# Will this change to a Trainium2 kernel pass its check?

The kernel runs 3 model parts in a row (lintf, moonenc, read2) on the 8 cores of one Trainium2 chip. It is written with Tile and Bass and kept as a source tree under src/, which a build step joins into one file. The check builds it, runs it in the instruction-level simulator with the race detector on, and compares the outputs with a reference. The source before the change passes.

## The change

~~~diff
--- a/src/lintf/layer.py
+++ b/src/lintf/layer.py
@@ -41,7 +41,7 @@
     with exchange.open_(k, 2, t.part[1]) as cc:
         send_tiles(k, cc, t.part[1], t.yq)
 def total(k, t):
-    other.total(k, t)
+    return other.Total(k, t)
 def keep_rows(k, t):
     rows = k.nc.dram_tensor("y0_mine", [96, 1024], BF)
     for y0, cols in zip(t.y0, (slice(0, FIRST), slice(FIRST, WIDTH))):
--- a/src/lintf/rest.py
+++ b/src/lintf/rest.py
@@ -1,5 +1,5 @@
 from src.common.arena import PSUM
-from src.common.core import counts, touch, whole
+from src.common.core import counts
 from src.common.products import product
 from src.lintf import finish
 from src.lintf.config import FIRST, HALF, TILES
@@ -27,15 +27,18 @@
         done[(k.e3, self.count)] = [t.hidT, t.w_dn, *(t.yq[i] for i in sorted(tiles)), *(k.banks[b] for b in BANKS)]
         if self.x is not None:
             done[(k.e1, 1)] = [self.x, t.y0[0]]
-def total(k, t):
-    done = {}
-    with k.tc.tile_critical(name="lintf_rest", done=done):
-        touch(k.nc.vector, t.y0[1])
+class Total:
+    def __init__(self, k, t):
+        self.k, self.t = k, t
+    def fill(self):
         for h in range(2):
-            finish.total(k, t, 1, h, BANKS[h]).then_inc(k.mm, 1)
-            k.nc.vector.wait_ge(k.mm, h + 1)
-            finish.add(k, t, 1, h, BANKS[h]).then_inc(k.mm_d, 1)
-        counts(done, (k.mm, 2))
-        done[(k.mm_d, 2)] = [t.y0[1], t.part[1], t.res, k.const.ones, k.const.b_mdown, k.const.ident, *(k.banks[b] for b in BANKS)]
-        whole(done)
+            finish.total(self.k, self.t, 1, h, BANKS[h]).then_inc(self.k.e0, 1)
+    def after(self):
+        for h in range(2):
+            self.k.nc.vector.wait_ge(self.k.e0, h + 1)
+            finish.add(self.k, self.t, 1, h, BANKS[h]).then_inc(self.k.e1, 1)
+    def end(self, done):
+        k, t = self.k, self.t
+        counts(done, (k.e0, 2))
+        done[(k.e1, 2)] = [t.y0[1], t.part[1], t.res, k.const.ones, k.const.b_mdown, k.const.ident, *(k.banks[b] for b in BANKS)]
 
--- a/src/moonenc/layer.py
+++ b/src/moonenc/layer.py
@@ -10,11 +10,19 @@
         enter.run(k, t, l, rows, beside)
         gain = exchange.scatter(cc, 0, t.got[:HEAD], t.out[:], "R e S n t -> S e R n t")
         exchange.arrived(cc, 0, gain, t.got)
-def attend_and_share(k, t, l, idle):
+def attend_and_share(k, t, l, idle, between=None):
+    if between:
+        attend.run(k, t, l, idle)
+        between()
+        with exchange.open_(k, 1, t.mixA) as cc:
+            share(k, t, cc)
+        return
     with exchange.open_(k, 1, t.mixA) as cc:
         attend.run(k, t, l, idle)
-        gain = exchange.scatter(cc, 0, t.mixA[:], t.mixT[:], "R e S t -> S e R t")
-        exchange.arrived(cc, 0, gain, t.mixA)
+        share(k, t, cc)
+def share(k, t, cc):
+    gain = exchange.scatter(cc, 0, t.mixA[:], t.mixT[:], "R e S t -> S e R t")
+    exchange.arrived(cc, 0, gain, t.mixA)
 def finish(k, t, l, idle, beside=None):
     tail.run(k, t, l, idle, beside)
 def round_rows(k, t):
--- a/src/read2/gate.py
+++ b/src/read2/gate.py
@@ -1,21 +1,22 @@
 from src.common.arena import PSUM
-from src.common import constants, flips, warm
+from src.common import constants, flips
 from src.common.core import Act, Alu, counts, touch, whole
 from src.common.products import product
 from src.read2 import roots
 from src.read2.config import HID, KT, rows_of
 class Fold:
-    def __init__(self, k, t):
-        self.k, self.t = k, t
-    def fill(self):
-        warm.inline(self.k, PSUM["idle"], 13)
+    def __init__(self, k, t, other):
+        self.k, self.t, self.other = k, t, other
+        self.fill = other.fill
     def after(self):
         k, t, gain = self.k, self.t, constants.column(self.k, "read2_g_m")
+        self.other.after()
         for kk in range(KT):
             n, w = rows_of(kk), t.w_gu[:, kk].rearrange("p j n -> p (j n)")
             put = k.nc.vector.tensor_scalar(w[:n], w[:n], gain[:n, kk:kk + 1], None, op0=Alu.mult)
         put.then_inc(k.e3, 1)
     def end(self, done):
+        self.other.end(done)
         done[(self.k.e3, 1)] = [self.t.w_gu, self.k.const.cols]
 def hidden(k, t):
     nc, ps = k.nc, k.banks[PSUM["read.gate"]]
--- a/src/read2/layer.py
+++ b/src/read2/layer.py
@@ -1,8 +1,8 @@
 from src.common import exchange
 from src.common.core import BF
 from src.read2 import enter, gate, gather, merge, readout
-def fold(k, t):
-    return gate.Fold(k, t)
+def fold(k, t, other):
+    return gate.Fold(k, t, other)
 def clear(k, t):
     merge.clear(k, t)
 def enter_and_share(k, t, x):
--- a/src/schedule.py
+++ b/src/schedule.py
@@ -45,14 +45,11 @@
     n = weights.run("load_table0", n, moonenc_plan.qkvo_loads(mt, ins, 1) + dn1 + tables[:2], pace=4)
     moonenc.enter_and_share(k, mt, 1, mt.x)
     table.run(k, rt, 0)
-    moonenc.attend_and_share(k, mt, 1, 4)
+    moonenc.attend_and_share(k, mt, 1, 4, lambda: lintf.share_rest(k, lt))
     table.run(k, rt, 1)
-    n = weights.run("load_read", n, read2_plan.mlp_loads(rt, ins), pace=5)
-    moonenc.finish(k, mt, 1, 0, read2.fold(k, rt))
-    lintf.share_rest(k, lt)
-    n = weights.run("load_table5", n, tables[5:])
+    n = weights.run("load_read", n, read2_plan.mlp_loads(rt, ins) + tables[5:], pace=5)
+    moonenc.finish(k, mt, 1, 0, read2.fold(k, rt, lintf.total(k, lt)))
     read2.enter_and_share(k, rt, mt.x)
-    lintf.total(k, lt)
     y0 = lintf.keep_rows(k, lt)
     read2.clear(k, rt)
     moonenc.round_rows(k, mt)
~~~

## Review

The diff moves lintf.share_rest between attend.run and the exchange of moonenc layer 1, and puts the adds of lintf.total into the filler of moonenc.finish. This look at src/schedule.py asks which calls stand before and after the moved ones, and which loads and exchanges they now pass.

~~~text
$ cat -n src/schedule.py | sed -n '1,75p'
1	from src.common import constants, core, norms, own, stream
2	from src.lintf import fold
3	from src.lintf import layer as lintf
4	from src.lintf import plan as lintf_plan
5	from src.moonenc import layer as moonenc
6	from src.moonenc import plan as moonenc_plan
7	from src.read2 import layer as read2
8	from src.read2 import plan as read2_plan
9	from src.read2 import table
10	def run(tc, ins, outs):
11	    k = core.Core(tc)
12	    k.const, k.norm, k.own = constants.place(k), norms.place(k), own.place(k)
13	    lt, mt, rt = lintf_plan.place(k), moonenc_plan.place(k), read2_plan.place(k)
14	    with tc.manual_schedule():
15	        program(k, lt, mt, rt, ins, outs)
16	    k.close()
17	def program(k, lt, mt, rt, ins, outs):
18	    weights = stream.Stream(k)
19	    tables = read2_plan.table_loads(rt, ins)
20	    n = weights.run("load_first", 0, lintf_plan.first_loads(lt, ins), queues=lintf_plan.FIRST_QUEUES)
21	    norms.prepare(k)
22	    constants.prepare(k)
23	    fold.selectors(k, lt)
24	    own.prepare(k)
25	    small = constants.late_loads(k.const, ins) + moonenc_plan.angle_loads(mt, ins)
26	    n = weights.run("load_lintf", n, lintf_plan.later_loads(lt, ins) + moonenc_plan.qkvo_loads(mt, ins, 0) + small)
27	    lintf.attend_and_share(k, lt)
28	    constants.turn_late(k)
29	    lintf.fold_up(k, lt, 5)
30	    lintf.project_and_share(k, lt)
31	    moonenc.heads(k, mt)
32	    moonenc.tables(k, mt)
33	    (up0, dn0), (up1, dn1) = (moonenc_plan.mlp_loads(mt, ins, l) for l in range(2))
34	    n = weights.run("load_moon0", n, up0 + dn0 + tables[2:3], pace=1)
35	    lintf.expand_and_share(k, lt, 10)
36	    table.run(k, rt, 2)
37	    lintf.finish(k, lt)
38	    n = weights.run("load_table3", n, tables[3:5], pace=2)
39	    moonenc.enter_and_share(k, mt, 0, lt.y0[0], lintf.rest(k, lt, 0, mt.x))
40	    table.run(k, rt, 3)
41	    n = weights.run("load_moon1", n, up1, pace=3)
42	    moonenc.attend_and_share(k, mt, 0, 4)
43	    table.run(k, rt, 4)
44	    moonenc.finish(k, mt, 0, 0, lintf.rest(k, lt, 6))
45	    n = weights.run("load_table0", n, moonenc_plan.qkvo_loads(mt, ins, 1) + dn1 + tables[:2], pace=4)
46	    moonenc.enter_and_share(k, mt, 1, mt.x)
47	    table.run(k, rt, 0)
48	    moonenc.attend_and_share(k, mt, 1, 4)
49	    table.run(k, rt, 1)
50	    n = weights.run("load_read", n, read2_plan.mlp_loads(rt, ins), pace=5)
51	    moonenc.finish(k, mt, 1, 0, read2.fold(k, rt))
52	    lintf.share_rest(k, lt)
53	    n = weights.run("load_table5", n, tables[5:])
54	    read2.enter_and_share(k, rt, mt.x)
55	    lintf.total(k, lt)
56	    y0 = lintf.keep_rows(k, lt)
57	    read2.clear(k, rt)
58	    moonenc.round_rows(k, mt)
59	    read2.gate_and_share(k, rt)
60	    table.run(k, rt, 5)
61	    read2.sum_and_share(k, rt)
62	    halves = [(y0[:, 512 * c:512 * c + 512], outs[0][:, 512 * c:512 * c + 512]) for c in range(2)]
63	    read2.read_and_share(k, rt, halves, (mt.y1[:], outs[1]), 7)
64	    read2.finish(k, rt, outs[2], 30)
~~~

src/schedule.py lines 48 to 55 show share_rest after finish and total after read2.enter_and_share before the change. The diff gives Total the methods fill, after and end; this grep asks where those are called.

~~~text
$ grep -rnE 'beside|\.fill\(|\.after\(|\.end\(|def (fill|after|end|run)\(' src
src/schedule.py:10:def run(tc, ins, outs):
src/common/stream.py:7:    def run(self, name, first, loads, pace=0, queues=(0,)):
src/common/exchange.py:40:    beside = view(room, other[0])
src/common/exchange.py:41:    arrived(cc, first + 1, gather(cc, first + 1, beside, other[0], "R p n -> S R p n"), room)
src/common/exchange.py:44:    store_rows(k, beside, other[1])
src/moonenc/norm.py:5:def run(k, t, x, gain, l, flipped, left_a, left_d, idle, beside=None):
src/moonenc/norm.py:11:    if beside:
src/moonenc/norm.py:12:        beside.fill()
src/moonenc/norm.py:26:    if beside:
src/moonenc/norm.py:27:        beside.after()
src/moonenc/tail.py:5:def run(k, t, l, idle, beside=None):
src/moonenc/tail.py:13:        mlp.run(k, t, l, beside)
src/moonenc/tail.py:20:        if beside:
src/moonenc/tail.py:21:            beside.end(done)
src/moonenc/layer.py:8:def enter_and_share(k, t, l, rows, beside=None):
src/moonenc/layer.py:10:        enter.run(k, t, l, rows, beside)
src/moonenc/layer.py:18:def finish(k, t, l, idle, beside=None):
src/moonenc/layer.py:19:    tail.run(k, t, l, idle, beside)
src/moonenc/mlp.py:19:def run(k, t, l, beside):
src/moonenc/mlp.py:21:    norm.run(k, t, t.x[:], "moonenc_g_m", l, 0, 0, 0, 13, beside)
src/moonenc/enter.py:52:def run(k, t, l, rows, beside=None):
src/moonenc/enter.py:58:        norm.run(k, t, rows[:, :WIDTH], "moonenc_g_a", l, 0, 0, 0, 12, beside)
src/moonenc/enter.py:80:        if beside:
src/moonenc/enter.py:81:            beside.end(done)
src/moonenc/outproj.py:6:def run(k, t, l):
src/moonenc/attend.py:4:def run(k, t, l, idle):
src/read2/readout.py:98:def run(k, t, idle):
src/read2/roots.py:7:def run(k, t, bank):
src/read2/merge.py:33:def run(k, t, idle):
src/read2/gate.py:10:    def fill(self):
src/read2/gate.py:12:    def after(self):
src/read2/gate.py:18:    def end(self, done):
src/read2/gate.py:56:def run(k, t):
src/read2/enter.py:5:def run(k, t, x):
src/read2/table.py:24:def run(k, t, q):
src/read2/gather.py:2:def run(k, t):
src/lintf/mlp.py:34:def run(k, t, idle):
src/lintf/rest.py:10:    def fill(self):
src/lintf/rest.py:20:    def after(self):
src/lintf/rest.py:23:    def end(self, done):
(42 lines in all)
~~~

The grep answers that src/moonenc/norm.py lines 12 and 27 call fill and after, and src/moonenc/tail.py line 21 calls end; it did not cover the semaphores e0, e1, e3, mm or mm_d. This look at norm.py asks which increments and waits stand around the two calls.

~~~text
$ cat -n src/moonenc/norm.py | sed -n '1,50p'
1	from src.common.arena import PSUM
2	from src.common import constants, flips, norms, warm
3	from src.moonenc.config import EPS, KP, KT, OWN
4	BANKS = PSUM["moon.norm"]
5	def run(k, t, x, gain, l, flipped, left_a, left_d, idle, beside=None):
6	    nc = k.nc
7	    gains = constants.column(k, gain, 4 * l)
8	    norms.stats(k, 0, x, OWN, EPS)
9	    norms.shift(k, 0, OWN)
10	    norms.scale(k, 0, t.h[:], x, OWN, nc.vector)
11	    if beside:
12	        beside.fill()
13	    else:
14	        warm.inline(k, PSUM["idle"], idle)
15	    nc.tensor.wait_ge(k.scaled, 1)
16	    for g in range(2):
17	        nc.tensor.wait_ge((k.flip_a, k.flip_d)[g], (left_a, left_d)[g])
18	        blocks = [t.h[:, n::KT] for n in (2 * g, 2 * g + 1)]
19	        flips.flip(k, BANKS[g], blocks, OWN).then_inc(k.flip, 1)
20	        engine = (nc.scalar, nc.vector)[g]
21	        engine.wait_ge(k.flip, flipped + g + 1)
22	        for j in range(2):
23	            n = 2 * g + j
24	            put = flips.gain_out(engine, t.hT[:KP, n, :], k.half(BANKS[g])[:KP, j * OWN:(j + 1) * OWN], gains[:KP, n:n + 1])
25	        put.then_inc((k.flip_a, k.flip_d)[g], 1)
26	    if beside:
27	        beside.after()
28	def ready(k, left_a, left_d):
29	    k.nc.tensor.wait_ge(k.flip_a, left_a + 1)
30	    k.nc.tensor.wait_ge(k.flip_d, left_d + 1)
~~~

norm.py shows that fill runs before the tensor wait on k.scaled at line 15 and that after runs behind the flip copies at line 27, so the place of Total is settled. This look at src/moonenc/mlp.py, which calls norm.run at line 21, asks which semaphores and banks the same block uses after that.

~~~text
$ cat -n src/moonenc/mlp.py | sed -n '1,60p'
1	from src.common.arena import PSUM
2	from src.common.core import Act, Alu
3	from src.common.products import product
4	from src.moonenc import norm
5	from src.moonenc.config import GROUPS, KP, KT, OWN, WIDTH
6	from src.moonenc.plan import weight
7	def up(k, t, l, g):
8	    w, (first, last) = weight(t, "w_up", l), GROUPS[g]
9	    for m in range(first, last):
10	        rows = [KP] * (KT - 1) + [KP + 1]
11	        steps = [(w[:rows[kk], kk, 128 * m:128 * m + 128], t.hT[:rows[kk], kk, :]) for kk in range(KT)]
12	        put = product(k, k.banks[PSUM["moon.up"][g]][:, OWN * (m - first):OWN * (m - first + 1)], steps)
13	    put.then_inc(k.mm, 1)
14	def gelu(k, t, g):
15	    first, last = GROUPS[g]
16	    k.nc.scalar.wait_ge(k.mm, 2 + g)
17	    k.nc.scalar.activation(t.gT[:, first:last, :].rearrange("p m t -> p (m t)"), k.banks[PSUM["moon.up"][g]][:, :OWN * (last - first)],
18	                           Act.Gelu_apprx_tanh).then_inc(k.mm_a, 1)
19	def run(k, t, l, beside):
20	    nc = k.nc
21	    norm.run(k, t, t.x[:], "moonenc_g_m", l, 0, 0, 0, 13, beside)
22	    norm.ready(k, 0, 0)
23	    nc.scalar.preload_act_table(Act.Gelu_apprx_tanh)
24	    for g in range(3):
25	        up(k, t, l, g)
26	        gelu(k, t, g)
27	    nc.scalar.preload_act_table(Act.Exp)
28	    out, w = k.banks[PSUM["moon.down"]][:OWN, :WIDTH], weight(t, "w_dn", l)
29	    nc.tensor.matmul(out, k.const.ones[:1, :OWN], weight(t, "b_dn", l)[:], start=True, stop=False)
30	    for g, (first, last) in enumerate(GROUPS):
31	        nc.tensor.wait_ge(k.mm_a, g + 1)
32	        for m in range(first, last):
33	            put = nc.tensor.matmul(out, t.gT[:, m, :], w[:, m, :], start=False, stop=m == 12)
34	    put.then_inc(k.mm, 1)
35	    nc.vector.wait_ge(k.mm, 5)
36	    nc.vector.tensor_tensor(t.x[:], out, t.x[:], op=Alu.add).then_inc(k.mm_d, 1)
~~~

mlp.py uses mm, mm_a and mm_d, with banks moon.up and moon.down; Total counts e0 and e1. Open hazards: Total's bank pair lying on moon banks, e0, e1 or e3 stirred elsewhere, and load_read overwriting lintf tiles before share_rest or Total. As both files import PSUM from src.common.arena, this look asks which banks are shared.

~~~text
$ cat -n src/common/arena.py | sed -n '1,75p'
1	from concourse import mybir
2	BF, F32 = mybir.dt.bfloat16, mybir.dt.float32
3	SIZE = {BF: 2, F32: 4}
4	REGIONS = {
5	    "const": (0, 6400),
6	    "mail": (6400, 3392),
7	    "moon": (9792, 66560),
8	    "table": (76352, 55296),
9	    "flip": (131648, 55296),
10	    "live": (186944, 25888),
11	}
12	TOTAL = 212832
13	BANKS, PAIRED = 8, 4
14	PSUM = {
15	    "lintf.flip": (0, 1),
16	    "lintf.sums": (5, 6, 7, 5),
17	    "lintf.qkv": (2, 3), "lintf.heads": 5,
18	    "lintf.rows": 4,
19	    "lintf.scores": 6, "lintf.state": 7,
20	    "lintf.mix": (0, 1, 0),
21	    "lintf.project": (0, 1), "lintf.norm2": (2, 3),
22	    "lintf.up": (0, 1, 2, 3, 4, 5, 6, 7), "lintf.down": (0, 1, 2, 3),
23	    "lintf.finish": 0, "lintf.rest": (1, 6),
24	    "moon.angles": 5, "moon.norm": (7, 5), "moon.k_q": (0, 2), "moon.v": (4, 5), "moon.heads": (3, 6),
25	    "moon.scores": (0, 1),
26	    "moon.rows": 4, "moon.by_token": 7, "moon.weights": (5, 6),
27	    "moon.mix": (7, 0, 2),
28	    "moon.project": 0, "moon.up": (1, 2, 3), "moon.down": 4,
29	    "read.enter": 0, "read.gate": 0, "read.roots": (1, 5), "read.hid": 2, "read.down": (3, 4),
30	    "read.logits": (0, 1, 2, 3), "read.flip": (4, 5), "read.out": (6, 7), "read.merge": (0, 4),
31	    "table": (0, 1, 2, 3),
32	    "idle": 6,
33	}
34	class Arena:
35	    def __init__(self, nc):
36	        self.nc, self.base, self.placed = nc, -(-nc.sbuf_base // 32) * 32, {}
37	        self.slab = nc.sbuf_tensor("slab", [128, TOTAL // 4], F32)
38	        self.slab.__enter__()
39	    def close(self):
40	        self.slab.__exit__(None, None, None)
41	    def place(self, name, region, at, shape, dtype):
42	        first, size = REGIONS[region]
43	        need = SIZE[dtype]
44	        for n in shape[1:]:
45	            need *= n
46	        assert at % 32 == 0 and at + need <= size, f"{name}: {at} + {need} bytes in {region} ({size})"
47	        assert name not in self.placed, name
48	        self.placed[name] = self.nc.alloc_sbuf_tensor_at(name, list(shape), dtype, offset=self.base + first + at)
49	        return self.placed[name]
50	    def place_all(self, prefix, rows):
51	        out = type(prefix, (), {})()
52	        for name, region, at, shape, dtype in rows:
53	            setattr(out, name, self.place(f"{prefix}_{name}", region, at, shape, dtype))
54	        return out
~~~

arena.py lines 23 and 28 answer that lintf.rest is (1, 6) and moon.up (1, 2, 3), so bank 1 is in both; moon.norm is (7, 5). The e0, e1, e3 hazard and the load_read hazard stay open. This look at src/lintf/rest.py asks whether BANKS is that pair, and how the old filler orders its reads against moon.up.

~~~text
$ cat -n src/lintf/rest.py | sed -n '1,45p'
1	from src.common.arena import PSUM
2	from src.common.core import counts, touch, whole
3	from src.common.products import product
4	from src.lintf import finish
5	from src.lintf.config import FIRST, HALF, TILES
6	BANKS = PSUM["lintf.rest"]
7	class Groups:
8	    def __init__(self, k, t, first, x=None):
9	        self.k, self.t, self.first, self.x, self.count = k, t, first, x, TILES
10	    def fill(self):
11	        k, t = self.k, self.t
12	        for m in range(self.count):
13	            i, h = divmod(self.first + m, 2)
14	            bank, cols = k.banks[BANKS[m % 2]][:, :HALF], slice(FIRST + HALF * h, FIRST + HALF * h + HALF)
15	            if m >= 2:
16	                k.nc.tensor.wait_ge(k.e3, m - 1)
17	            product(k, bank, [(t.hidT[:, kk, i, :], t.w_dn[:, kk, cols]) for kk in range(4)]).then_inc(k.e2, 1)
18	            k.nc.scalar.wait_ge(k.e2, m + 1)
19	            k.nc.scalar.copy(t.yq[i][:, HALF * h:HALF * h + HALF], bank).then_inc(k.e3, 1)
20	    def after(self):
21	        if self.x is not None:
22	            self.k.nc.scalar.copy(self.x[:], self.t.y0[0][:]).then_inc(self.k.e1, 1)
23	    def end(self, done):
24	        k, t = self.k, self.t
25	        counts(done, (k.e2, self.count))
26	        tiles = {(self.first + m) // 2 for m in range(self.count)}
27	        done[(k.e3, self.count)] = [t.hidT, t.w_dn, *(t.yq[i] for i in sorted(tiles)), *(k.banks[b] for b in BANKS)]
28	        if self.x is not None:
29	            done[(k.e1, 1)] = [self.x, t.y0[0]]
30	def total(k, t):
31	    done = {}
32	    with k.tc.tile_critical(name="lintf_rest", done=done):
33	        touch(k.nc.vector, t.y0[1])
34	        for h in range(2):
35	            finish.total(k, t, 1, h, BANKS[h]).then_inc(k.mm, 1)
36	            k.nc.vector.wait_ge(k.mm, h + 1)
37	            finish.add(k, t, 1, h, BANKS[h]).then_inc(k.mm_d, 1)
38	        counts(done, (k.mm, 2))
39	        done[(k.mm_d, 2)] = [t.y0[1], t.part[1], t.res, k.const.ones, k.const.b_mdown, k.const.ident, *(k.banks[b] for b in BANKS)]
40	        whole(done)
~~~

rest.py answers that BANKS is (1, 6); the old filler's bank 1 readers are scalar copies at line 19 of fill, ahead of norm.py line 25, while Total's adds come after it. rest.py line 4 imports src/lintf/finish.py. This look asks which engine and banks finish.total and finish.add write and read, and on which tiles.

~~~text
$ cat -n src/lintf/finish.py | sed -n '1,50p'
1	from src.common.arena import PSUM
2	from src.common.core import Alu, counts, touch, whole
3	from src.common.products import product, row_of_ones
4	from src.lintf.config import FIRST, HALF, OWN
5	BANK = PSUM["lintf.finish"]
6	def columns(c, h):
7	    if c == 0:
8	        return slice(0, FIRST), slice(0, FIRST)
9	    return slice(FIRST + HALF * h, FIRST + HALF * h + HALF), slice(HALF * h, HALF * h + HALF)
10	def total(k, t, c, h, bank):
11	    cols, mine = columns(c, h)
12	    parts = [(k.const.ident[:OWN, :OWN], t.part[c][:, r, mine]) for r in range(8)]
13	    return product(k, k.banks[bank][:OWN, :mine.stop - mine.start], [row_of_ones(k, OWN, k.const.b_mdown[:, cols]), *parts])
14	def add(k, t, c, h, bank):
15	    cols, mine = columns(c, h)
16	    return k.nc.vector.tensor_tensor(t.y0[c][:, mine], k.banks[bank][:OWN, :mine.stop - mine.start], t.res[:, cols], op=Alu.add)
17	def first(k, t):
18	    done = {}
19	    with k.tc.tile_critical(name="lintf_finish", done=done):
20	        touch(k.nc.vector, t.y0[0])
21	        total(k, t, 0, 0, BANK).then_inc(k.mm, 1)
22	        k.nc.tensor.nop().then_inc(k.pace, 1)
23	        k.nc.vector.wait_ge(k.mm, 1)
24	        add(k, t, 0, 0, BANK).then_inc(k.mm_d, 1)
25	        counts(done, (k.mm, 1))
26	        done[(k.mm_d, 1)] = [t.y0[0], t.part[0], t.res, k.const.ones, k.const.b_mdown, k.const.ident, k.banks[BANK]]
27	        whole(done)
~~~

finish.py answers that total is a product into the given bank, with OWN rows and t.part operands, and that add at line 16 is a vector read of that bank. Tile ownership and e0, e1, e3 in the enclosing block are open. This look at src/moonenc/tail.py, which calls mlp.run and end, asks what that block lists and which mm count.

~~~text
$ cat -n src/moonenc/tail.py | sed -n '1,40p'
1	from src.common import norms, warm
2	from src.common.core import counts, touch, whole
3	from src.moonenc import mlp, outproj
4	from src.moonenc.plan import weight
5	def run(k, t, l, idle, beside=None):
6	    done, c, b = {}, k.const, k.banks
7	    with k.tc.tile_critical(name=f"moon_tail{l}", done=done):
8	        touch(k.nc.vector, t.x, t.h, t.hT)
9	        touch(k.nc.scalar, t.hT, t.gT)
10	        touch(k.nc.gpsimd, k.norm.root)
11	        warm.inline(k, 4, idle)
12	        outproj.run(k, t, l)
13	        mlp.run(k, t, l, beside)
14	        more = norms.finish(k, done, 1)
15	        counts(done, (k.flip, 2), (k.flip_a, 1), (k.flip_d, 1), (k.mm, 5), (k.mm_a, 3))
16	        done[(k.mm, 1)] = [weight(t, "w_o", l)]
17	        done[(k.mm_d, 2)] = [
18	            t.x, t.h, t.hT, t.mixA, t.gT, *(weight(t, n, l) for n in ("w_up", "w_dn", "b_dn")), c.ident, c.late_f, c.ones, *b, *more,
19	        ]
20	        if beside:
21	            beside.end(done)
22	        whole(done)
~~~

tail.py line 17 lists every bank under mm_d 2, so banks are handed over as a block, not within it; mm counts 5. Open: e0, e1 and e3 use, and the touch of y0[1] that the diff drops. This grep asks where touch, counts, whole and the e semaphores are defined and used.

~~~text
$ grep -rnE '\be[0-3]\b|def (touch|counts|whole)|"e[0-3]"|tile_critical\(' src
src/common/core.py:13:    "e0", "e1", "e2", "e3",
src/common/core.py:30:def counts(done, *pairs):
src/common/core.py:33:def whole(done):
src/common/core.py:37:def touch(engine, *tensors):
src/common/stream.py:9:        with k.tc.tile_critical(name=name, done=done):
src/moonenc/tail.py:7:    with k.tc.tile_critical(name=f"moon_tail{l}", done=done):
src/moonenc/weigh.py:9:    k.nc.tensor.wait_ge(k.e1, 2)
src/moonenc/weigh.py:19:    k.nc.tensor.wait_ge(k.e1, 1)
src/moonenc/enter.py:54:    with k.tc.tile_critical(name=f"moon_enter{l}", done=done):
src/moonenc/scores.py:6:    k.nc.vector.tensor_copy(t.qB[:HEAD].rearrange("p (r t) -> p r t", r=8), t.got[:HEAD, :, 1, :]).then_inc(k.e0, 1)
src/moonenc/scores.py:9:        k.nc.gpsimd.tensor_copy(dst[:HEAD].rearrange("p (r t) -> p r t", r=8), t.got[:HEAD, :, n, :]).then_inc(k.e1, 1)
src/moonenc/scores.py:11:    k.nc.tensor.wait_ge(k.e0, 1)
src/moonenc/prepare.py:8:    with k.tc.tile_critical(name="moon_tables", done=done):
src/moonenc/prepare.py:13:        nc.gpsimd.memset(t.hT[96:, 3, :], 1.0).then_inc(k.e0, 1)
src/moonenc/prepare.py:14:        nc.gpsimd.wait_ge(k.e0, 1)
src/moonenc/prepare.py:16:            nc.gpsimd.memset(t.got[rows, :, 0, :], 0.0).then_inc(k.e0, 1)
src/moonenc/prepare.py:19:        done[(k.e0, 3)] = [t.hT, t.got]
src/moonenc/prepare.py:23:    with k.tc.tile_critical(name="moon_heads", done=done):
src/moonenc/prepare.py:24:        nc.gpsimd.memset(t.V[:, :, HEAD:HEAD + 1], 1.0).then_inc(k.e0, 1)
src/moonenc/prepare.py:25:        nc.gpsimd.wait_ge(k.e0, 1)
src/moonenc/prepare.py:27:            nc.gpsimd.memset(rows[32:64, :], 0.0).then_inc(k.e0, 1)
src/moonenc/prepare.py:28:            nc.gpsimd.wait_ge(k.e0, 2 if rows is t.qB else 4)
src/moonenc/prepare.py:29:            nc.gpsimd.memset(rows[64:, :], 0.0).then_inc(k.e0, 1)
src/moonenc/prepare.py:30:        nc.gpsimd.wait_ge(k.e0, 5)
src/moonenc/prepare.py:31:        nc.gpsimd.memset(t.kB[MAX_ROW:MAX_ROW + 1, :], 1.0).then_inc(k.e0, 1)
src/moonenc/prepare.py:32:        done[(k.e0, 6)] = [t.V, t.kB, t.qB]
src/moonenc/attend.py:6:    with k.tc.tile_critical(name=f"moon_attend{l}", done=done):
src/moonenc/attend.py:45:    counts(done, (k.e0, 1), (k.e1, 2), (k.score, 6), (k.score_d, 6), (k.low, 6), (k.flip, 4), (k.flip_d, 6), (k.mm, weigh.COUNT), (k.exp, weigh.COUNT),
src/read2/readout.py:11:    nc.vector.tensor_copy(t.xK[:].rearrange("p k (r a) -> p k r a", r=8), t.hA[:].rearrange("p r k a -> p k r a")).then_inc(k.e3, 1)
src/read2/readout.py:14:        nc.vector.tensor_scalar(t.hf[:, kk, :], t.xK[:, kk, :], gain[:, kk:kk + 1], None, op0=Alu.mult).then_inc(k.e3, 1)
src/read2/readout.py:18:    put.then_inc(k.e3, 1)
src/read2/readout.py:26:            k.nc.tensor.wait_ge(k.e3, 2 + kk)
src/read2/readout.py:29:        k.nc.tensor.wait_ge(k.e3, 6)
src/read2/readout.py:44:    softmax.weights(k, t.alpha[:, c:c + 1], t.neg[:, c - 1:c], -1.0, t.neg[:, c:c + 1]).then_inc(k.e0, 1)
src/read2/readout.py:78:        nc.vector.wait_ge(k.e0, c)
src/read2/readout.py:100:    with k.tc.tile_critical(name="read_out", done=done):
src/read2/readout.py:151:    counts(done, (k.e3, 6), (k.score, 12), (k.score_d, 12), (k.low, 4), (k.e0, 3), (k.exp, 12), (k.flip, 12), (k.flip_d, 12), (k.pv, 12))
src/read2/merge.py:8:    with k.tc.tile_critical(name="read_clear", done=done):
src/read2/merge.py:12:        k.nc.gpsimd.memset(t.stA[:], 1.0).then_inc(k.e0, 1)
src/read2/merge.py:13:        done[(k.e0, 1)] = [*t.oA, t.stA, t.hf]
(110 lines in all)
~~~

The grep named src/common/core.py lines 13, 30, 33 and 37, and printed 40 of 110 lines, so it does not settle the complete use of e0 or e1. This look at core.py asks what touch, counts and whole do.

~~~text
$ cat -n src/common/core.py | sed -n '1,60p'
1	from concourse import mybir
2	from src.common import arena
3	BF, F32 = mybir.dt.bfloat16, mybir.dt.float32
4	Act, Alu, AX = mybir.ActivationFunctionType, mybir.AluOpType, mybir.AxisListType
5	EVENTS = (
6	    "stat", "rsq", "shift", "scaled",
7	    "flip", "flip_a", "flip_d",
8	    "mm", "mm_a", "mm_d",
9	    "low", "exp", "top",
10	    "val", "val_a",
11	    "score", "score_a", "score_d",
12	    "pv", "pv_d", "pv_a",
13	    "e0", "e1", "e2", "e3",
14	)
15	class Core:
16	    def __init__(self, tc):
17	        self.tc, self.nc = tc, tc.nc
18	        nc = self.nc
19	        self.arena = arena.Arena(nc)
20	        self.pairs = [nc.alloc_psum_tensor(f"pair{b}", [128, 1024], F32) for b in range(arena.PAIRED // 2)]
21	        single = [nc.alloc_psum_tensor(f"bank{b}", [128, 512], F32) for b in range(arena.PAIRED, arena.BANKS)]
22	        self.banks = [pair[:, 512 * h:512 * h + 512] for pair in self.pairs for h in range(2)] + [one[:] for one in single]
23	        for name in EVENTS:
24	            setattr(self, name, tc.alloc_semaphore(name))
25	        self.pace = tc.alloc_semaphore("pace")
26	    def half(self, b):
27	        return self.banks[b].bitcast(BF)
28	    def close(self):
29	        self.arena.close()
30	def counts(done, *pairs):
31	    for event, count in pairs:
32	        done.setdefault((event, count), [])
33	def whole(done):
34	    for event, tensors in done.items():
35	        handles = {str(one.name): one for one in (getattr(t, "tensor", t) for t in tensors)}
36	        done[event] = [one[:] for one in handles.values()]
37	def touch(engine, *tensors):
38	    engine.clobber_nop([engine.lower_ap(getattr(t, "tensor", t)[:]) for t in tensors])
~~~

core.py shows that touch is a clobber nop on whole tensors, counts registers targets and whole widens to whole tensors; whether dropping it for y0[1] matters is not shown. The load_read hazard on part[1], res, y0[1] and yq is open. arena.place takes a region and offset, so this grep asks where those tiles and the read2 loads lie.

~~~text
$ grep -rnE '\(f?"(part|res|yq|y0|mixA|mixT|got|w_gu|w_d|w_down|b_|t?able|tab|hidT)[^"]*", *"|"(flip|live|mail)", *[0-9A-Za-z]' src
src/common/constants.py:22:        ("b_o", "const", 1728, (1, 1024), BF),
src/common/constants.py:23:        ("b_mdown", "const", 3776, (1, 1024), BF),
src/common/constants.py:61:    return loads + [bias_row(ins, t, row) for row in ("b_o", "b_mdown")]
src/common/own.py:5:    return k.arena.place("own", "flip", 45056, (128, TILES * (OWN + PART)), BF)
src/moonenc/plan.py:10:            (f"w_dn{l}", "moon", at + 13312, (128, 13, 416), BF),
src/moonenc/plan.py:11:            (f"b_dn{l}", "moon", at + 24128, (1, 416), BF),
src/moonenc/plan.py:14:        ("pT", "live", 0, (128, 4608), BF),
src/moonenc/plan.py:15:        ("turn", "live", 0, (96, 4, 8, 16, 2), F32),
src/moonenc/plan.py:16:        ("out", "live", 4096, (52, 8, 3, 96), BF),
src/moonenc/plan.py:17:        ("vB", "live", 4608, (52, 768), BF),
src/moonenc/plan.py:18:        ("gT", "live", 0, (128, 13, 96), BF),
src/moonenc/plan.py:19:        ("got", "live", 17952, (128, 8, 3, 96), BF),
src/moonenc/plan.py:20:        ("kB", "flip", 51200, (128, 768), BF),
src/moonenc/plan.py:21:        ("qB", "flip", 52736, (128, 768), BF),
src/moonenc/plan.py:22:        ("V", "flip", 54304, (128, 6, 53), BF),
src/moonenc/plan.py:23:        ("mix", "live", 9216, (128, 6, 52), BF),
src/moonenc/plan.py:24:        ("mixT", "live", 9856, (52, 8, 96), BF),
src/moonenc/plan.py:25:        ("hd_k", "live", 9216, (96, 8, 52), BF),
src/moonenc/plan.py:26:        ("hd_q", "live", 10048, (96, 8, 52), BF),
src/moonenc/plan.py:27:        ("mixA", "live", 11392, (52, 8, 96), BF),
src/moonenc/plan.py:28:        ("h", "live", 12928, (96, 416), BF),
src/moonenc/plan.py:29:        ("hT", "live", 24896, (128, 4, 96), BF),
src/moonenc/plan.py:30:        ("x", "live", 22848, (96, 416), F32),
src/moonenc/plan.py:31:        ("nm", "live", 24512, (128, 6), BF),
src/moonenc/plan.py:32:        ("inv", "live", 24544, (128, 6), F32),
src/moonenc/plan.py:33:        ("tab", "live", 24576, (96, 2, 16, 2), F32),
src/moonenc/plan.py:34:        ("raw", "live", 22848, (128, 6, 2, 16), BF),
src/moonenc/plan.py:35:        ("y1", "live", 12928, (96, 416), BF),
src/read2/plan.py:5:        *((f"tab{q}", "table", 9216 * q, (128, 8, 576), BF) for q in range(PAIRS)),
src/read2/plan.py:6:        *((f"wide{q}", "flip", 9216 * q, (128, 4, 1024), BF) for q in range(PAIRS)),
src/read2/plan.py:7:        *((f"last{q}", "flip", 9216 * q + 8192, (128, 512), BF) for q in range(PAIRS)),
src/read2/plan.py:11:        ("o", "mail", 0, (128, 576), BF),
src/read2/plan.py:12:        ("st", "mail", 1152, (128, 2), F32),
src/read2/plan.py:14:        ("w_gu", "moon", 16640, (128, 5, 2, 192), BF),
src/read2/plan.py:15:        ("w_dn", "moon", 20480, (96, 2, 640), BF),
src/read2/plan.py:19:        ("hidT", "moon", 25472, (96, 2, 128), BF),
src/read2/plan.py:20:        ("xT", "mail", 1664, (128, 5, 16), BF),
src/read2/plan.py:21:        ("xA", "mail", 1856, (128, 8, 5, 16), BF),
src/read2/plan.py:24:        ("yT", "mail", 0, (128, 8, 5, 16), BF),
src/read2/plan.py:27:        ("zT", "mail", 1664, (128, 5, 16), BF),
(63 lines in all)
~~~

The grep shows read2's tab tiles at table offsets by pair, w_gu and w_dn in moon, and mixA in live; its list stopped before any lintf tile. By schedule.py line 4 the lintf rows belong to src/lintf/plan.py. This look asks where y0, res, part and yq lie against the loads.

~~~text
$ cat -n src/lintf/plan.py | sed -n '1,70p'
1	from src.common.core import BF, F32
2	def place(k):
3	    t = k.arena.place_all("lintf", [
4	        *((f"x{i}", "table", 2048 * i, (128, 1024), BF) for i in range(6)),
5	        ("xT", "table", 12288, (128, 8, 768), BF),
6	        *((f"w_{n}", "table", 24576 + 2048 * j, (128, 8, 128), BF) for j, n in enumerate("qkv")),
7	        ("high", "table", 30720, (6, 384), BF),
8	        ("pairs", "table", 31488, (6, 384), BF),
9	        ("rows", "table", 32256, (6, 6, 128), BF),
10	        ("six", "table", 33792, (128, 6, 6), BF),
11	        ("b6", "table", 33888, (128, 8, 6), BF),
12	        ("sel", "table", 34016, (128, 12), BF), ("low", "table", 34048, (6, 1), F32), ("one", "table", 34080, (128, 1), F32),
13	        ("e", "table", 39936, (128, 3, 256), F32),
14	        ("w_g", "table", 43008, (128, 8, 3, 128), BF),
15	        ("qk", "table", 33792 + 320, (128, 3, 384), BF),
16	        ("g_row", "table", 36864, (1, 1024), BF), ("b_row", "table", 50688, (1, 1024), BF), ("b_qkv", "table", 52736, (1, 384), BF),
17	        ("state", "table", 53504, (128, 2, 65), BF),
18	        ("g_cols", "const", 1440, (128, 8), F32),
19	        ("w_o", "flip", 0, (128, 8, 1024), BF),
20	        ("w_up", "flip", 16384, (128, 8, 512), BF),
21	        ("b_up", "flip", 54272, (128, 4), F32),
22	        ("w_dn", "moon", 54912, (128, 4, 1024), BF),
23	        *((f"h2A{c}", "flip", 32768 + 3072 * c, (128, 8, 2, 96), BF) for c in range(4)),
24	        ("hidT", "table", 0, (128, 4, 6, 128), BF),
25	        ("part0", "flip", 0, (96, 8, 416), BF), ("part1", "moon", 0, (96, 8, 608), BF),
26	        ("sT", "live", 0, (128, 6, 2, 256), BF),
27	        ("qkT", "live", 6144, (128, 3, 768), BF),
28	        *((f"yp{i}", "live", 2048 * i, (128, 416), BF) for i in range(6)),
29	        *((f"yq{i}", "table", 46080 + 1216 * i, (128, 608), BF) for i in range(6)),
30	        ("va", "flip", 51200, (128, 6, 2, 65), BF),
31	        ("mix", "live", 13856, (128, 6, 128), BF),
32	        ("mixT", "mail", 0, (128, 8, 6, 16), BF),
33	        ("mixA", "mail", 1856, (128, 8, 96), BF),
34	        ("res", "live", 13856, (96, 1024), F32),
35	        *((f"h2T{c}", "mail", 384 * c, (128, 2, 96), BF) for c in range(4)),
36	        ("h2", "live", 19616, (96, 1024), BF),
37	        ("y0_0", "mail", 0, (96, 416), BF), ("y0_1", "moon", 9984, (96, 608), BF),
38	    ])
39	    t.x = [getattr(t, f"x{i}") for i in range(6)]
40	    t.w = [t.w_q, t.w_k, t.w_v]
41	    t.y0 = [t.y0_0, t.y0_1]
42	    t.h2A, t.h2T = [t.h2A0, t.h2A1, t.h2A2, t.h2A3], [t.h2T0, t.h2T1, t.h2T2, t.h2T3]
43	    t.yp, t.yq = ([getattr(t, f"{name}{i}") for i in range(6)] for name in ("yp", "yq"))
44	    t.part = [t.part0, t.part1]
45	    return t
46	def first_loads(t, ins):
47	    rows = [(t.g_row, t.g_row[:], ins["lintf_g_a"].rearrange("(o n) -> o n", o=1)), (t.b_row, t.b_row[:], ins["lintf_b_a"].rearrange("(o n) -> o n", o=1))]
48	    x = [(t.x[i], t.x[i][:], ins["lintf_x"][128 * i:128 * i + 128, :]) for i in range(6)]
49	    w = [(t.w[j], t.w[j][:], ins["lintf_w_" + n].rearrange("(p k) n -> p k n", p=128)) for j, n in enumerate("qkv")]
50	    own = [(t.b_qkv, t.b_qkv[:, 128 * j:128 * j + 128], ins["lintf_b_" + n].rearrange("(o n) -> o n", o=1)) for j, n in enumerate("qkv")]
51	    return [*rows, w[0], w[1], w[2], x[1], x[0], *own, *x[2:]]
52	FIRST_QUEUES = (0, 1, 0, 1, 0, 1) + 8 * (0,)
53	def later_loads(t, ins):
54	    loads = []
55	    for w, n, order, parts in ((t.w_o, "w_o", "(k p)", 4), (t.w_up, "w_mup", "(p k)", 2), (t.w_dn, "w_mdown", "(k p)", 2)):
56	        src = ins["lintf_" + n].rearrange(f"{order} n -> p k n", p=128)
57	        step = src.shape[1] // parts
58	        loads += [(w, w[:, c * step:(c + 1) * step, :], src[:, c * step:(c + 1) * step, :]) for c in range(parts)]
59	    return loads
~~~

src/lintf/plan.py puts res at live 13856, part1 at moon 0, y0_1 at moon 9984 and yq in table; the place of layer 1's w_o against part1 and y0_1 was not read and stays open. Bank 1 is decided by printed lines: add reads it behind the flip_d increment that releases moon.up. Does the check report that race?

## Verdict

1. The change moves share_rest ahead of tail 1 and splits total: products in fill, vector adds in after (norm.py 12 and 27).
2. Before, total had its own block. tail.py 17 lists all banks under mm_d 2, and total listed its banks too, so Tile likely ordered total against moon.up.
3. Now one block holds both, and arena.py gives lintf.rest (1, 6) and moon.up (1, 2, 3). Bank 1 is shared.
4. norm.py 21 to 25: the vector engine copies its flip and increments flip_d. Line 27 then lets it wait for e0 1 and run add for h=0, which reads bank 1 (finish.py 16).
5. The tensor engine passes norm.ready on flip_a 1 and flip_d 1 (norm.py 28-30), then up group 0 writes bank 1 from column 0 (mlp.py 12). Neither wait covers add: its e1 increment follows flip_d, and no tensor wait on e1 stands in mlp.py or norm.py. This hazard likely fires. The old Groups filler read bank 1 by scalar copies ahead of flip_a.
6. Bank 6 is absent from moon.norm, moon.up and moon.down, so those uses do not meet it.
7. Open, weighed less: w_o against part1 and y0_1 in moon, the dropped touch, e0/e1 use in outproj and norms, the earlier table load, the exchange order of share_rest.

Forecast: data race.

## The check

~~~text
tile_stack_lintf_moonenc_read2.py: 48 modules, 2028 lines
E   concourse.bass_interp.WorkerRaceCondition: Worker process crashed during simulation: 1 (exit code 1), 2 (exit code 1), 3 (exit code 1), 4 (exit code 1), 5 (exit code 1), 6 (exit code 1), 7 (exit code 1), 8 (exit code 1)
E   Worker 1 raised bass_rust.PsumBankConflict: PSUM bank conflict (core 0): DVE READ(pair0) and the earlier PE WRITE(pair0) both use PSUM bank 1, partitions 0-31, and nothing orders them: the earlier instruction is PE instruction #1165 and engine DVE is only synchronized with PE instructions through #1159. Two engines may not access one 2048-byte PSUM bank within the same 32-partition quadrant at the same time, reads included and whether or not their bytes overlap (here partitions 0-127 on PE and 0-95 on DVE): the bank is one single-ported RAM per partition and the hardware does not arbitrate. On trn2 the NEFF runs to completion and NRT reports TRAINIUM_NC_ERROR_TYPE_PSUM_COLLISION (NRT_EXEC_COMPLETED_WITH_ERR, code 1004), a colliding read can return corrupted data and a colliding Activation or DVE write is mostly dropped; measured for every pairing of a PE write, an Activation read or write and a DVE read or write in one block, clean across quadrants and across banks. Order the two with a semaphore wait, or put them on different banks. (neuron-cc's scheduler fences such pairs, in a
E   Prior Instruction I-2861 :  PE Matmult out=[dt.float32@pair0_set+608:[[1024, 128], [1, 96]]] in=[dt.bfloat16@timed_kernel/moon_hT_201_set+96:[[384, 104], [1, 96]], dt.bfloat16@timed_kernel/moon_w_up1_183_set+1792:[[6656, 104], [1, 128]]] start_tensor_calc=False stop_tensor_calc=False tile_size=(128, 128) tile_position=(0, 0)  layer=timed_kernel
E   Current Instruction I-2845 : DVE TensorTensor wait:S[mm]>=30 out=[dt.bfloat16@timed_kernel/lintf_y0_1_171_set:[[608, 96], [1, 304]]] in=[dt.float32@pair0_set+512:[[1024, 96], [1, 304]], dt.float32@timed_kernel/lintf_res_164_set+416:[[1024, 96], [1, 304]]] op=AluOpType.add  update:S[e1]++1 layer=timed_kernel
E   Prior WRITE AP: PhysicalAccessPattern(ap=[[1024, 128], [1, 96]], offset=608, dtype=dt.float32, dynamic_ap_info=None, memref='pair0', memsetref='pair0_set', shape_register=None, bass_ap=None)
E   Current READ AP: PhysicalAccessPattern(ap=[[1024, 96], [1, 304]], offset=512, dtype=dt.float32, dynamic_ap_info=None, memref='pair0', memsetref='pair0_set', shape_register=None, bass_ap=None)
E   Prior Instruction Traceback:
E     File "test_sim_stack_lintf_moonenc_read2.py", line 1161, in test_tile_stack_lintf_moonenc_read2
E       _rtest()
E     File "test_sim_stack_lintf_moonenc_read2.py", line 867, in test_tile_stack_lintf_moonenc_read2
E       _ret = tile_stack_lintf_moonenc_read2_kernel(tc, ins, outs)
E     File "src/main.py:13, in tile_stack_lintf_moonenc_read2_kernel
E       schedule__run(tc, ins, outs)
E     File "src/schedule.py:15, in schedule__run
E       schedule__program(k, lt, mt, rt, ins, outs)
E     File "src/schedule.py:51, in schedule__program
E       moonenc_layer__finish(k, mt, 1, 0, read2_layer__fold(k, rt, lintf_layer__total(k, lt)))
E     File "src/moonenc/layer.py:27, in moonenc_layer__finish
E       moonenc_tail__run(k, t, l, idle, beside)
E     File "src/moonenc/tail.py:13, in moonenc_tail__run
E       moonenc_mlp__run(k, t, l, beside)
E     File "src/moonenc/mlp.py:25, in moonenc_mlp__run
E       moonenc_mlp__up(k, t, l, g)
E     File "src/moonenc/mlp.py:12, in moonenc_mlp__up
E       put = common_products__product(k, k.banks[common_arena__PSUM["moon.up"][g]][:, moonenc_config__OWN * (m - first):moonenc_config__OWN * (m - first + 1)], steps)
E     File "src/common/products.py:3, in common_products__product
E       put = k.nc.tensor.matmul(out, lhsT, rhs, start=first and n == 0, stop=last and n == len(steps) - 1)
E   Current Instruction Traceback:
E     File "test_sim_stack_lintf_moonenc_read2.py", line 1161, in test_tile_stack_lintf_moonenc_read2
E       _rtest()
E     File "test_sim_stack_lintf_moonenc_read2.py", line 867, in test_tile_stack_lintf_moonenc_read2
E       _ret = tile_stack_lintf_moonenc_read2_kernel(tc, ins, outs)
E     File "src/main.py:13, in tile_stack_lintf_moonenc_read2_kernel
E       schedule__run(tc, ins, outs)
E     File "src/schedule.py:15, in schedule__run
E       schedule__program(k, lt, mt, rt, ins, outs)
E     File "src/schedule.py:51, in schedule__program
E       moonenc_layer__finish(k, mt, 1, 0, read2_layer__fold(k, rt, lintf_layer__total(k, lt)))
E     File "src/moonenc/layer.py:27, in moonenc_layer__finish
E       moonenc_tail__run(k, t, l, idle, beside)
...
E       lintf_finish__add(self.k, self.t, 1, h, lintf_rest__BANKS[h]).then_inc(self.k.e1, 1)
E     File "src/lintf/finish.py:16, in lintf_finish__add
E       return k.nc.vector.tensor_tensor(t.y0[c][:, mine], k.banks[bank][:lintf_config__OWN, :mine.stop - mine.start], t.res[:, cols], op=common_core__Alu.add)
E   (The other workers' errors are in this exception's `raised`, and on stderr.)
1 failed
~~~

## Finding the cause

The output names DVE read against the earlier PE write in bank 1: add for h=0 at finish.py line 16 and moon.up at mlp.py line 12. Open are other conflicts behind this one. This grep of check.log asks whether other workers report a different pair or bank.

~~~text
$ grep -rnE 'PSUM bank conflict|Conflict|Race|Current Instruction I|Prior Instruction I|raised' check.log
605:E   concourse.bass_interp.WorkerRaceCondition: Worker process crashed during simulation: 1 (exit code 1), 2 (exit code 1), 3 (exit code 1), 4 (exit code 1), 5 (exit code 1), 6 (exit code 1), 7 (exit code 1), 8 (exit code 1)
606:E   Worker 1 raised bass_rust.PsumBankConflict: PSUM bank conflict (core 0): DVE READ(pair0) and the earlier PE WRITE(pair0) both use PSUM bank 1, partitions 0-31, and nothing orders them: the earlier instruction is PE instruction #1165 and engine DVE is only synchronized with PE instructions through #1159. Two eng
608:E   Prior Instruction I-2861 :  PE Matmult out=[dt.float32@pair0_set+608:[[1024, 128], [1, 96]]] in=[dt.bfloat16@timed_kernel/moon_hT_201_set+96:[[384, 104], [1, 96]], dt.bfloat16@timed_kernel/moon_w_up1_183_set+1792:[[6656, 104], [1, 128]]] start_tensor_calc=False stop_tensor_calc=False tile_size=(128, 128) tile_p
609:E   Current Instruction I-2845 : DVE TensorTensor wait:S[mm]>=30 out=[dt.bfloat16@timed_kernel/lintf_y0_1_171_set:[[608, 96], [1, 304]]] in=[dt.float32@pair0_set+512:[[1024, 96], [1, 304]], dt.float32@timed_kernel/lintf_res_164_set+416:[[1024, 96], [1, 304]]] op=AluOpType.add  update:S[e1]++1 layer=timed_kernel
662:E   (The other workers' errors are in this exception's `raised`, and on stderr.)
~~~

The grep of the first part listed w_dn of each layer at moon offsets of at plus 13312, and left w_o open. This look at src/moonenc/plan.py asks where w_o and at lie against part1 at moon 0 and y0_1 at moon 9984.

~~~text
$ cat -n src/moonenc/plan.py | sed -n '1,60p'
1	from src.common.core import BF, F32
2	from src.moonenc.config import KP
3	def place(k):
4	    rows = [(f"w_{n}{l}", "moon", 3328 * j, (KP, 4, 416), BF) for j, n in enumerate("qkv") for l in range(2)]
5	    rows += [(f"w_o{l}", "moon", 9984, (52, 8, 416), BF) for l in range(2)]
6	    for l in range(2):
7	        at = 16640 + 24960 * l
8	        rows += [
9	            (f"w_up{l}", "moon", at, (KP + 1, 4, 1664), BF),
10	            (f"w_dn{l}", "moon", at + 13312, (128, 13, 416), BF),
11	            (f"b_dn{l}", "moon", at + 24128, (1, 416), BF),
12	        ]
13	    return k.arena.place_all("moon", rows + [
14	        ("pT", "live", 0, (128, 4608), BF),
15	        ("turn", "live", 0, (96, 4, 8, 16, 2), F32),
16	        ("out", "live", 4096, (52, 8, 3, 96), BF),
17	        ("vB", "live", 4608, (52, 768), BF),
18	        ("gT", "live", 0, (128, 13, 96), BF),
19	        ("got", "live", 17952, (128, 8, 3, 96), BF),
20	        ("kB", "flip", 51200, (128, 768), BF),
21	        ("qB", "flip", 52736, (128, 768), BF),
22	        ("V", "flip", 54304, (128, 6, 53), BF),
23	        ("mix", "live", 9216, (128, 6, 52), BF),
24	        ("mixT", "live", 9856, (52, 8, 96), BF),
25	        ("hd_k", "live", 9216, (96, 8, 52), BF),
26	        ("hd_q", "live", 10048, (96, 8, 52), BF),
27	        ("mixA", "live", 11392, (52, 8, 96), BF),
28	        ("h", "live", 12928, (96, 416), BF),
29	        ("hT", "live", 24896, (128, 4, 96), BF),
30	        ("x", "live", 22848, (96, 416), F32),
31	        ("nm", "live", 24512, (128, 6), BF),
32	        ("inv", "live", 24544, (128, 6), F32),
33	        ("tab", "live", 24576, (96, 2, 16, 2), F32),
34	        ("raw", "live", 22848, (128, 6, 2, 16), BF),
35	        ("y1", "live", 12928, (96, 416), BF),
36	    ])
37	def weight(t, name, l):
38	    return getattr(t, f"{name}{l}")
39	def qkvo_loads(t, ins, l):
40	    out = []
41	    for n in "kqv":
42	        w = weight(t, f"w_{n}", l)
43	        out.append((w, w[:], ins[f"moonenc_w_{n}"][l].rearrange("(p k) n -> p k n", p=KP)))
44	    w = weight(t, "w_o", l)
45	    return out + [(w, w[:], ins["moonenc_w_o"][l].rearrange("(h e) n -> e h n", h=8))]
46	def mlp_loads(t, ins, l):
47	    up, dn, bd = (weight(t, n, l) for n in ("w_up", "w_dn", "b_dn"))
48	    return [
49	        (up, up[:KP], ins["moonenc_w_up"][l].rearrange("(p k) n -> p k n", p=KP)),
50	        (up, up[KP:, 3, :], ins["moonenc_b_up"][l].rearrange("(o n) -> o n", o=1)),
51	    ], [
52	        (dn, dn[:], ins["moonenc_w_down"][l].rearrange("(k p) n -> p k n", p=128)),
53	        (bd, bd[:], ins["moonenc_b_down"][l].rearrange("(o n) -> o n", o=1)),
54	    ]
55	def angle_loads(t, ins):
56	    return [(t.raw, t.raw[:, :, j, :], ins[n].rearrange("(i p) n -> p i n", p=128)) for j, n in enumerate(("moonenc_cos", "moonenc_sin"))]
~~~

check.log shows bank 1 and the instruction pair for worker 1 (core 0); the other seven workers are listed as crashed, without their errors. Moon plan lines 4 and 5 put w_q, w_k and w_v in 0 to 9984 and w_o at 9984, so part1 misses w_o and y0_1 overlays it. A cure could wait on e1, so this grep asks whether outproj or norms touches e0 or e1.

~~~text
$ grep -rnE '\.e[01]\b' src
src/moonenc/weigh.py:9:    k.nc.tensor.wait_ge(k.e1, 2)
src/moonenc/weigh.py:19:    k.nc.tensor.wait_ge(k.e1, 1)
src/moonenc/scores.py:6:    k.nc.vector.tensor_copy(t.qB[:HEAD].rearrange("p (r t) -> p r t", r=8), t.got[:HEAD, :, 1, :]).then_inc(k.e0, 1)
src/moonenc/scores.py:9:        k.nc.gpsimd.tensor_copy(dst[:HEAD].rearrange("p (r t) -> p r t", r=8), t.got[:HEAD, :, n, :]).then_inc(k.e1, 1)
src/moonenc/scores.py:11:    k.nc.tensor.wait_ge(k.e0, 1)
src/moonenc/prepare.py:13:        nc.gpsimd.memset(t.hT[96:, 3, :], 1.0).then_inc(k.e0, 1)
src/moonenc/prepare.py:14:        nc.gpsimd.wait_ge(k.e0, 1)
src/moonenc/prepare.py:16:            nc.gpsimd.memset(t.got[rows, :, 0, :], 0.0).then_inc(k.e0, 1)
src/moonenc/prepare.py:19:        done[(k.e0, 3)] = [t.hT, t.got]
src/moonenc/prepare.py:24:        nc.gpsimd.memset(t.V[:, :, HEAD:HEAD + 1], 1.0).then_inc(k.e0, 1)
src/moonenc/prepare.py:25:        nc.gpsimd.wait_ge(k.e0, 1)
src/moonenc/prepare.py:27:            nc.gpsimd.memset(rows[32:64, :], 0.0).then_inc(k.e0, 1)
src/moonenc/prepare.py:28:            nc.gpsimd.wait_ge(k.e0, 2 if rows is t.qB else 4)
src/moonenc/prepare.py:29:            nc.gpsimd.memset(rows[64:, :], 0.0).then_inc(k.e0, 1)
src/moonenc/prepare.py:30:        nc.gpsimd.wait_ge(k.e0, 5)
src/moonenc/prepare.py:31:        nc.gpsimd.memset(t.kB[MAX_ROW:MAX_ROW + 1, :], 1.0).then_inc(k.e0, 1)
src/moonenc/prepare.py:32:        done[(k.e0, 6)] = [t.V, t.kB, t.qB]
src/moonenc/attend.py:45:    counts(done, (k.e0, 1), (k.e1, 2), (k.score, 6), (k.score_d, 6), (k.low, 6), (k.flip, 4), (k.flip_d, 6), (k.mm, weigh.COUNT), (k.exp, weigh.COUNT),
src/read2/readout.py:44:    softmax.weights(k, t.alpha[:, c:c + 1], t.neg[:, c - 1:c], -1.0, t.neg[:, c:c + 1]).then_inc(k.e0, 1)
src/read2/readout.py:78:        nc.vector.wait_ge(k.e0, c)
src/read2/readout.py:151:    counts(done, (k.e3, 6), (k.score, 12), (k.score_d, 12), (k.low, 4), (k.e0, 3), (k.exp, 12), (k.flip, 12), (k.flip_d, 12), (k.pv, 12))
src/read2/merge.py:12:        k.nc.gpsimd.memset(t.stA[:], 1.0).then_inc(k.e0, 1)
src/read2/merge.py:13:        done[(k.e0, 1)] = [*t.oA, t.stA, t.hf]
src/read2/merge.py:17:    softmax.lowest(k, t.tiny[:, 0:1], t.stA[:, :, 0]).then_inc(k.e0, 1)
src/read2/merge.py:18:    nc.scalar.wait_ge(k.e0, 1)
src/read2/merge.py:19:    softmax.weights(k, t.wt[:], t.stA[:, :, 0], 1.0, t.tiny[:, 0:1]).then_inc(k.e1, 1)
src/read2/merge.py:20:    nc.vector.wait_ge(k.e1, 1)
src/read2/merge.py:49:        counts(done, (k.e0, 1), (k.e1, 1), (k.e2, 4), (k.e3, 1), (k.mm, 1))
src/read2/gate.py:24:    nc.vector.tensor_copy(t.xK[:].rearrange("p k (r a) -> p k r a", r=8), t.xA[:].rearrange("p r k a -> p k r a")).then_inc(k.e0, 1)
src/read2/gate.py:25:    nc.tensor.wait_ge(k.e0, 1)
src/read2/gate.py:67:        counts(done, (k.e0, 1), (k.mm, 1), (k.mm_a, 1), (k.mm_d, 1), (k.flip, 1), (k.flip_a, 1), (k.pv, 2))
src/read2/enter.py:11:        nc.vector.tensor_copy(t.x2[:, :416], x[:OWN, :]).then_inc(k.e0, 1)
src/read2/enter.py:13:        nc.scalar.copy(t.x2[:, WIDTH:], x[:OWN, 96:160]).then_inc(k.e1, 1)
src/read2/enter.py:14:        nc.tensor.wait_ge(k.e0, 1)
src/read2/enter.py:15:        nc.tensor.wait_ge(k.e1, 1)
src/read2/enter.py:19:        counts(done, (k.e0, 1), (k.e1, 1), (k.flip, 1))
src/read2/gather.py:8:        nc.vector.tensor_tensor(t.zT[:], t.z[:], t.xT[:], op=Alu.add).then_inc(k.e0, 1)
src/read2/gather.py:9:        done[(k.e0, 1)] = [t.yA, t.xT, t.z, t.zT]
src/lintf/rest.py:22:            self.k.nc.scalar.copy(self.x[:], self.t.y0[0][:]).then_inc(self.k.e1, 1)
src/lintf/rest.py:29:            done[(k.e1, 1)] = [self.x, t.y0[0]]
(63 lines in all)
~~~

The 40 of 63 printed lines contain none from outproj or norms, which is not a complete list. tail.py line 12 places outproj ahead of Total. This look at src/moonenc/outproj.py asks whether it touches e0, e1 or bank 6, and whether the vector engine waits on mm before y0_1 overlays w_o.

~~~text
$ cat -n src/moonenc/outproj.py | sed -n '1,30p'
1	from src.common.arena import PSUM
2	from src.common.core import Alu
3	from src.common.products import product
4	from src.moonenc.config import HEADS, OWN, WIDTH
5	from src.moonenc.plan import weight
6	def run(k, t, l):
7	    nc, w = k.nc, weight(t, "w_o", l)
8	    product(k, k.banks[PSUM["moon.project"]][:OWN, :WIDTH], [(t.mixA[:, h, :], w[:, h, :]) for h in range(HEADS)]).then_inc(k.mm, 1)
9	    nc.tensor.nop().then_inc(k.pace, 1)
10	    nc.vector.wait_ge(k.mm, 1)
11	    nc.vector.tensor_tensor(t.x[:], k.banks[PSUM["moon.project"]][:OWN, :WIDTH], t.x[:], op=Alu.add).then_inc(k.mm_d, 1)
12	    nc.vector.drain()
~~~

tail.py line 14 calls norms.finish in the same block, so this look at src/common asks which lines name e0, e1 or e3 or a bank there, since a new tensor wait on e1 counts inside that block.

~~~text
$ grep -rnE '\.e[0-3]\b|banks\[|def (stats|shift|scale|finish)\(' src/common
src/common/warm.py:5:        k.nc.tensor.matmul(k.banks[bank][:, :128 * blocks].rearrange("p (o n) -> p o n", o=blocks), ident[:], wide, start=True, stop=True)
src/common/core.py:27:        return self.banks[b].bitcast(BF)
src/common/norms.py:27:def stats(k, n, x, rows, eps):
src/common/norms.py:34:def shift(k, n, rows):
src/common/norms.py:40:def scale(k, n, h, x, rows, engine):
src/common/norms.py:51:def finish(k, done, count):
~~~

outproj.py lines 8 to 11 show vector waiting on mm 1 before Total, so w_o is read before y0_1 overlays it; outproj names neither e0 nor e1, and the src/common grep printed no e semaphore accesses. Does one tensor wait on e1, placed in Total.after ahead of norm.ready, let the check pass?

The message names the vector add of finish.py line 16 (I-2845, h=0) reading bank 1 and the earlier tensor matmul of mlp.py line 12 (I-2861) writing it. arena.py lines 23 and 28 give bank 1 to both lintf.rest and moon.up. In norm.py the vector engine increments flip_d at line 25 and runs Total.after at line 27. The tensor engine passes norm.ready on flip_a 1 and flip_d 1, then starts moon.up group 0, while the add is still to come; nothing makes it wait for e1. The change set this off by placing finish.add in Total.after inside the tail block, where the bank list at tail.py line 17 orders nothing. One tensor wait on e1 1 after the add orders it.

~~~diff
--- a/src/lintf/rest.py
+++ b/src/lintf/rest.py
@@ -37,6 +37,7 @@
         for h in range(2):
             self.k.nc.vector.wait_ge(self.k.e0, h + 1)
             finish.add(self.k, self.t, 1, h, BANKS[h]).then_inc(self.k.e1, 1)
+        self.k.nc.tensor.wait_ge(self.k.e1, 1)
     def end(self, done):
         k, t = self.k, self.t
         counts(done, (k.e0, 2))
~~~

The check likely passes. The tensor engine waits for the h=0 add before moon.up group 0 overwrites bank 1; the add needs e0 1 from products issued earlier on that engine, so no cycle arises. The h=1 add reads bank 6, which the listed moon.norm, moon.up and moon.down banks do not include.

~~~text
tile_stack_lintf_moonenc_read2.py: 48 modules, 2029 lines
Relative error of output 0 in the simulator: 2.978e-03
Relative error of output 1 in the simulator: 3.474e-03
Relative error of output 2 in the simulator: 1.018e-02
1 passed
~~~

## Why

arena.py gives bank 1 to both lintf.rest and moon.up. The change put finish.add into Total.after, which norm.py reaches at line 27, behind the vector engine's flip_d increment at line 25. The tensor engine could pass norm.ready on flip_a and flip_d and start moon.up, while no wait covered the h=0 add. The check reported a PsumBankConflict on worker 1 between that add (I-2845) and a moon.up matmul (I-2861). With one tensor wait on e1 added at the end of Total.after and nothing else altered, the check passed. In the tail blocks, bank 1 held where its lintf.rest reader stood ahead of the awaited flip_a increment (Groups' scalar copies) or itself made an awaited one (Total's h=0 add, on e1), and failed where the add followed flip_d with no such wait.

Read before the verdict: src/schedule.py:1-75, src/moonenc/norm.py:1-50, src/moonenc/mlp.py:1-60, src/common/arena.py:1-75, src/lintf/rest.py:1-45, src/lintf/finish.py:1-50, src/moonenc/tail.py:1-40, src/common/core.py:1-60, src/lintf/plan.py:1-70.
